# Will this change to a Trainium2 kernel pass its check?

The kernel runs 3 model parts in a row (sdxl, openelm, qwen317) on the 8 cores of one Trainium2 chip. It is written with Tile and Bass and kept as a source tree under src/, which a build step joins into one file. The check builds it, runs it in the instruction-level simulator with the race detector on, and compares the outputs with a reference. The source before the change passes.

## The change

~~~diff
--- a/src/common/exchange.py
+++ b/src/common/exchange.py
@@ -8,17 +8,21 @@
     for dst, src, kind, pattern, sizes in sends:
         inc += cc.remote_dma_broadcast_einops(dst, src, remote_sem=recv, sizes=sizes or None, **{kind: pattern})
     cc.wait_inc(recv, inc, acquire=acquire, block_collective=block)
-def mark(k, cc, sem, delay):
-    cc.remote_sem_update_broadcast(sem, signals=TO_THE_HBM_SIBLING)
-    cc.wait_inc(sem, 1, block_collective=True)
+def mark(k, delay=1, pair=None):
+    if pair:
+        cc, sem = pair
+        cc.remote_sem_update_broadcast(sem, signals=TO_THE_HBM_SIBLING)
+        cc.wait_inc(sem, 1, block_collective=True)
     with section(k, "mark") as s:
         for _ in range(delay):
             s.pool.wait(s.pool, s.pool.did(s.pool.eng.memset(k.t["mark"][:], 0.0)))
         s.finished(s.pool, "mark")
 @contextmanager
-def around(k, groups, stream=None):
-    received = [ap for _, acquire in groups for ap in acquire]
-    with k.tc.collective(replica_groups=ALL, shared_outs=received, sems=len(groups), stream=stream) as cc:
+def around(k, groups, stream=None, output=None):
+    received = [ap for _, acquire in groups for ap in acquire] + ([output[0][:]] if output else [])
+    with k.tc.collective(replica_groups=ALL, shared_outs=received, sems=len(groups) + bool(output), stream=stream) as cc:
+        if output:
+            to_rank_zero(k, cc, [(cc.sems[-1], *output)])
         left = list(zip(cc.sems, groups))
         def send_next():
             recv, (sends, acquire) = left.pop(0)
@@ -31,12 +35,12 @@
         gather(k, cc, cc.sems[1:], pairs, delay)
         if output:
             to_rank_zero(k, cc, [(cc.sems[0], *output)])
-def gather(k, cc, sems, pairs, delay=0):
+def gather(k, cc, sems, pairs, delay=0, block=True):
     counts = [cc.remote_dma_broadcast_einops(dst, src, remote_sem=recv, repeat="R p f -> S p R f") for recv, (dst, src) in zip(sems, pairs)]
     if delay:
-        mark(k, cc, sems[-1], delay)
+        mark(k, delay, (cc, sems[-1]))
     for recv, count, (dst, _) in zip(sems, counts, pairs):
-        cc.wait_inc(recv, count, acquire=[dst], block_collective=True)
+        cc.wait_inc(recv, count, acquire=[dst], block_collective=block)
 def to_rank_zero(k, cc, sends, own=True):
     for rank, arm in arms(k):
         if rank:
--- a/src/common/fold.py
+++ b/src/common/fold.py
@@ -22,8 +22,7 @@
                                      start=first and i == steps[0], stop=last and i == steps[-1])
         counts.append(pe.did(inst))
     return counts
-PIECES = ((0, 2), (2, 5))
-def layer_norm(s, pair, n, gain, bias, xg, xn, st, small, stage, eps, ahead=None, beside=None):
+def layer_norm(s, pair, n, gain, bias, xg, xn, cuts, st, small, stage, eps, ahead=None, beside=None):
     k, pe, act, dve = s.k, s.pe, s.act, s.dve
     bn, mom, tot = st[:, 0:12].rearrange("p (a b) -> p a b", b=6), st[:, 12:14], st[:, 14:18]
     ahead() if ahead else warm(s, 2, stage)
@@ -52,15 +51,15 @@
     dve.wait(dve, dve.did(dve.eng.scalar_tensor_tensor(out=halves(xg[:]), in0=pair[:, :, 0:320], scalar=tot[:, 0:1], in1=halves(gain), op0=Alu.subtract, op1=Alu.mult)))
     beat(s, dve, stage)
     dve.wait(act, a)
-    pieces = [slice(128 * a, 128 * b) for a, b in PIECES]
+    pieces = [slice(128 * a, 128 * b) for a, b in cuts]
     return [dve.did(dve.eng.scalar_tensor_tensor(out=xn[:, c], in0=xg[:, c], scalar=r, in1=bias[:, c], op0=Alu.mult, op1=Alu.add)) for c in pieces]
-def turn(s, xn, ready, outs, banks):
+def turn(s, xn, ready, cuts, outs, banks):
     pe, done = s.pe, []
-    for (a, b), bank, n, lane, out in zip(PIECES, banks, ready, (s.act, s.dve), outs):
+    for (a, b), bank, n, lane, out in zip(cuts, banks, ready, (s.act, s.dve, s.act), outs):
         ps = bank.bitcast(BF16)[:, 0:128 * (b - a)].rearrange("p (j n) -> p j n", j=b - a)
         pe.wait(*n)
         for j in range(a, b):
             inst = pe.eng.transpose(ps[:, j - a, :], xn[:, 128 * j:128 * j + 128], s.k.t["ident"][:, :])
-        done.append(lane.take(pe, pe.did(inst), out, ps.rearrange("p j (c n) -> p j c n", c=2)))
+        done.append((lane, lane.take(pe, pe.did(inst), out, ps.rearrange("p j (c n) -> p j c n", c=2))))
     return done
 
--- a/src/common/outputs.py
+++ b/src/common/outputs.py
@@ -3,9 +3,10 @@
 def own(s, dst, src):
     s.pool.did(s.pool.eng.tensor_copy(dst[:, 0, :], src[:]))
     s.finished(s.pool, dst, src)
-def store(k, rows, last):
-    for rank, _ in arms(k, mybir.EngineType.SP, mybir.EngineType.Activation):
+def store(k, rows, last=False):
+    queues = (k.sp, k.act) if last else (k.sp,)
+    for rank, _ in arms(k, mybir.EngineType.SP, *[mybir.EngineType.Activation] * last):
         if not rank:
-            for i, (out, src) in enumerate(rows + last):
-                (k.act if i > len(rows) else k.sp).dma_start(out=out, in_=src)
+            for i, (out, src) in enumerate(rows):
+                queues[i % len(queues)].dma_start(out=out, in_=src)
 
--- a/src/common/quarter.py
+++ b/src/common/quarter.py
@@ -14,7 +14,7 @@
     width, t = ps.shape[-1], s.k.t
     ss, r, xb = st[:, 0:1], st[:, 1:2], t["rows_bf"][:, 0:width]
     act.wait(pe, n)
-    warm(s, 2, stage)
+    warm(s, 1, stage)
     squares = act.did(act.eng.activation(t["squares"][:, 0:width], ps, Act.Square, accum_out=ss))
     pe.wait(act, squares)
     act.wait(pe, pe.did(pe.eng.matmul(small[:, 0:1], t["pair4"][:, :], ss, start=True, stop=True)))
@@ -24,7 +24,6 @@
     act.wait(act, act.did(act.eng.activation(r, small[:, 0:1], Act.Ln, scale=1.0 / (4 * width), bias=k.eps[eps])))
     beat(s, act, stage)
     dve.wait(act, act.did(act.eng.activation(r, r, Act.Exp, scale=-0.5)))
-    beat(s, act, stage)
     pe.wait(dve, dve.did(dve.eng.tensor_scalar(out=t["diag"][:], in0=t["ident"][:, :], scalar1=r, scalar2=None, op0=Alu.mult)))
     blocks = width // 128
     v = bank[:, 0:width].rearrange("p (j n) -> p j n", j=blocks)
--- a/src/openelm/attn.py
+++ b/src/openelm/attn.py
@@ -1,7 +1,7 @@
 from src.common.arena import BF16
 from src.common.order import section
 from src.common.softmax import divide, exponentials, minus_max
-from src.common.warm import paced, warm
+from src.common.warm import warm
 from src.openelm.config import KEY_HEADS, TOKENS
 from src.openelm.rows import norm_turn
 def attend(s):
@@ -57,19 +57,20 @@
     return pe.did(project(2))
 def sums(t):
     return t.bank("e_attn", "sums")[:, 0:384]
+def start(s):
+    t = s.k.t
+    s.pe.eng.matmul(sums(t), t["identf"][:, :], t["resid"][:, 0:384], start=True, stop=False)
 def run(k):
     t = k.t
     with section(k, "openelm_attn") as s:
         s.early(s.act, t["ste"][:, 20:21], t["e_P"][:, 0, 0:1])
         s.early(s.dve, t["ste"][:, 16:17])
-        s.pe.eng.matmul(sums(t), t["identf"][:, :], t["resid"][:, 0:384], start=True, stop=False)
         warm(s, 2, "e_attn")
-        paced(s, 2, "e_attn")
         n = attend(s)
         counts = norm_turn(s, sums(t), n, [t["e_hSa"][:], t["e_hSb"][:, 0:4, :], t["e_hSb"][:, 4:8, :]], "openelm_g_m", t.bank("e_attn", "small"), t.bank("e_attn", "rows_turned"), "e_attn")
         s.ready(s.dve, counts[0], t["e_hSa"])
         s.ready(s.dve, counts[2], t["e_hSb"])
-        s.finished(s.pe, *(t[x] for x in ("e_qT", "kvR", "ident", "identf", "pair4", "e_mask", "e_v", "e_P", "e_PT", "e_mT", "e_wo", "resid", "rows_bf", "diag", "ste")), *k.pair)
+        s.finished(s.pe, *(t[x] for x in ("e_qT", "kvR", "ident", "pair4", "e_mask", "e_v", "e_P", "e_PT", "e_mT", "e_wo", "rows_bf", "diag", "ste")), *k.pair)
         s.finished(s.act, *(t[x] for x in ("e_P", "ste", "e_PT", "e_mT", "squares", "epsc")), *k.pair)
         s.finished(s.dve, *(t[x] for x in ("e_v", "e_P", "e_PT", "e_mT", "rows_bf", "diag", "ident", "ste", "vecs1", "resid")), *k.pair)
 
--- a/src/openelm/ffn.py
+++ b/src/openelm/ffn.py
@@ -1,10 +1,11 @@
 from src.common.banks import Banks
-from src.common.exchange import all_gather, around, pieces_to_owners
+from src.common.exchange import around, pieces_to_owners
 from src.common.kernel import Act
 from src.common.matmul import gated, partial_sums
 from src.common.order import section
 from src.common.warm import paced, warm
 from src.openelm.config import KT, ROWS, SENT, TOKENS
+from src.qwen317 import rows as intake
 def up(s, banks):
     t, last, first = s.k.t, len(ROWS) - 1, SENT[0]
     pieces_ = [t[f"e_hR{c}"][:].rearrange("p r (i m t) -> p i m r t", i=n, m=2) for c, n in zip("ab", SENT)]
@@ -34,30 +35,29 @@
     t = k.t
     with section(k, "openelm_ffn") as s:
         s.act.eng.preload_act_table(Act.Silu)
-        warm(s, 6, "e_ffn")
-        paced(s, 6, "e_ffn")
+        intake.start(s)
+        warm(s, 3, "e_ffn")
+        paced(s, 5, "e_ffn")
         s.dve.did(s.dve.eng.memset(t["e_hid"][64:128, len(ROWS) - 1, :], 0.0))
         banks = Banks(s, "e_ffn")
         ready = up(s, banks)
         partial_sums(s, banks, lambda a, m: t["e_hid"][:, a, 128 * m:128 * m + 128], lambda a: t["e_wdn"][:, a, :], range(len(ROWS)), ready,
                      pieces(t), (s.act, s.dve, s.act))
-        s.finished(s.pe, "ident", "e_hRa", "e_hRb", "e_wg", "e_wu", "e_wdn", "e_hid")
+        s.finished(s.pe, "ident", "identf", "resid", "e_hRa", "e_hRb", "e_wg", "e_wu", "e_wdn", "e_hid")
         s.finished(s.act, "e_sil", *k.pair)
         s.finished(s.dve, "e_sil", "e_hid", *k.pair)
-def gather(k):
-    all_gather(k, [(k.t["e_hR" + x][:], k.t["e_hS" + x][:].rearrange("p k n -> p (k n)")) for x in "ab"])
+def rows(k):
+    return [(k.t["e_hR" + x][:], k.t["e_hS" + x][:].rearrange("p k n -> p (k n)")) for x in "ab"]
 def exchange(k):
     t = k.t
-    return around(k, pieces_to_owners([(t["e_rsRa"], [(0, t["e_rsS0"])]), (t["e_rsRb"], [(0, t["e_rsS1a"]), (768, t["e_rsS1b"])])]), stream="sums")
-class Total:
-    def __init__(self, s):
-        t = s.k.t
-        self.s, self.p = s, t.bank("q_intake", "sums")[:, 0:384]
-        s.pe.eng.matmul(self.p, t["identf"][:, :], t["resid"][:, 0:384], start=True, stop=False)
-    def take(self):
-        t, pe = self.s.k.t, self.s.pe
-        for m, name in enumerate(("e_rsRa", "e_rsRb")):
-            for q in range(4):
-                inst = pe.eng.matmul(self.p[32 * q:32 * q + 32, :], t["sumE"][:, m].rearrange("p e t -> p (e t)"), t[name][:, 384 * q:384 * q + 384], start=False, stop=m == 1)
-        return self.s.act.take(pe, pe.did(inst), t["y1"][:], self.p)
+    return around(k, pieces_to_owners([(t["e_rsRa"], [(0, t["e_rsS0"])]), (t["e_rsRb"], [(0, t["e_rsS1a"]), (768, t["e_rsS1b"])])]), stream="sums",
+                  output=(t["y0R"], t["y0"]))
+def total(s):
+    t, pe = s.k.t, s.pe
+    p = t.bank("q_intake", "sums")[:, 0:384]
+    pe.eng.matmul(p, t["identf"][:, :], t["resid"][:, 0:384], start=True, stop=False)
+    for m, name in enumerate(("e_rsRa", "e_rsRb")):
+        for q in range(4):
+            inst = pe.eng.matmul(p[32 * q:32 * q + 32, :], t["sumE"][:, m].rearrange("p e t -> p (e t)"), t[name][:, 384 * q:384 * q + 384], start=False, stop=m == 1)
+    return s.act.take(pe, pe.did(inst), t["y1"][:], p)
 
--- a/src/openelm/hand_over.py
+++ b/src/openelm/hand_over.py
@@ -1,6 +1,6 @@
 from src.common.order import section
 from src.common.outputs import own
-from src.openelm import qkv
+from src.openelm import attn, qkv
 from src.openelm.rows import Intake
 from src.sdxl import ffn
 from src.common.warm import paced, warm
@@ -23,7 +23,10 @@
         y0.take()
         kv, q = qkv.project(s, ready)
         qkv.keys(s, kv)
-        qkv.queries(s, q)
+        def next_sums():
+            s.pe.wait(s.dve)
+            attn.start(s)
+        qkv.queries(s, q, next_sums)
         s.finished(s.pe, *(t[x] for x in ("ident", "identf", "pair4", "sumE", "sumO", "lanes7", "rows7", "rsRa", "rsRb", "resid", "rows_bf", "diag", "ste", "e_hT", "e_wq", "e_wkv", "e_rot")), *k.pair)
         s.finished(s.act, *(t[x] for x in ("y0", "hid", "squares", "ste", "epsc", "e_q5", "e_sq")), *k.pair)
         s.finished(s.dve, *(t[x] for x in ("y0", "hid", "rows_bf", "diag", "ident", "ste", "vecs1", "e_hT", "resid", "e_q5", "e_qr", "e_rot", "e_sq", "e_tmp", "e_tab", "e_qT")), *k.pair)
--- a/src/openelm/plan.py
+++ b/src/openelm/plan.py
@@ -4,7 +4,7 @@
              ("kv_turned", (1,), ("small",)), ("q_turned", (2,), ("turned",))],
     "e_attn": [("scores", (0, 1, 2), ()), ("spare", (5,), ()), ("turned", (3, 4, 5), ("spare",)), ("values", (6,), ()), ("sums", (7,), ()),
                ("mixed", (6, 0, 3), ("values", "scores", "turned")), ("small", (1,), ("scores",)), ("rows_turned", (2,), ("scores",))],
-    "e_ffn": [("spare", (7,), ()), ("ring", tuple(range(8)), ("spare",))],
+    "e_ffn": [("picked", (7,), ()), ("spare", (6,), ()), ("ring", tuple(range(7)), ("spare",))],
 }
 REGIONS = [
     ("e_wq", 25600, [128, 12, 768], BF16, "s_ag", "e_in"),
@@ -20,8 +20,8 @@
     ("e_iq", 211072, [128, 1], F32, "s_ag", "s_ffn"),
     ("e_ik", 206080, [128, 256], BF16, "s_ffn", "s_ffn"),
     ("kvR", 125952, [128, 8, 3, 32], BF16, "s_oproj", "e_attn"),
-    ("e_hRa", 150528, [128, 8, 128], BF16, "e_ag", "e_ffn"),
-    ("e_hRb", 152576, [128, 8, 256], BF16, "e_ag", "e_ffn"),
+    ("e_hRa", 127488, [128, 8, 128], BF16, "s_oproj", "e_ffn"),
+    ("e_hRb", 141312, [128, 8, 256], BF16, "s_oproj", "e_ffn"),
     ("e_rsRa", 156672, [128, 1536], BF16, "e_rs", "q_in"),
     ("e_rsRb", 159744, [128, 1536], BF16, "e_rs", "q_in"),
     ("y1R", 61440, [128, 8, 384], BF16, "e_ffn", "end"),
--- a/src/openelm/qkv.py
+++ b/src/openelm/qkv.py
@@ -1,6 +1,6 @@
 from src.common.arena import BF16
 from src.common.kernel import Act, Alu, AX
-from src.common.warm import beat, warm
+from src.common.warm import warm
 from src.openelm.config import EPS
 def project(s, ready):
     t, pe = s.k.t, s.pe
@@ -50,16 +50,17 @@
     m = pe.did(pe.eng.transpose(ps[:, 0:96], t["e_rot"][:, 4:6, :].rearrange("p a n -> p (a n)"), t["ident"][0:96, 0:96]))
     act.wait(pe, m)
     s.ready(act, act.did(act.eng.copy(t["e_kvS"][:], ps[:, 0:96])), t["e_kvS"])
-def queries(s, n):
+def queries(s, n, meanwhile):
     t, pe, act, dve, heads = s.k.t, s.pe, s.act, s.dve, Turn(s, slice(0, 4))
     p = t.pair_of("e_in", "products")[0:96, 0, 0:256]
     a = act.take(pe, n, t["e_q5"][:, 0:4, :], p)
     squares = act.did(act.eng.activation(heads.sq, p, Act.Square))
-    beat(s, act, "e_in", 2)
     dve.wait(act, a)
     turned = heads.products()
     dve.wait(act, squares)
     act.wait(dve, dve.did(dve.eng.tensor_reduce(out=heads.ss, in_=heads.sq, axis=AX.X, op=Alu.add)))
+    meanwhile()
+    warm(s, 2, "e_in")
     pe.wait(dve, heads.scale(turned, heads.rstd()))
     pq = t.bank("e_in", "q_turned")[0:64].bitcast(BF16)[:, 0:384].rearrange("p (g n) -> p g n", g=4)
     for g in range(4):
@@ -67,7 +68,6 @@
     dve.wait(pe, pe.did(inst))
     for j in range(3):
         dve.did(dve.eng.tensor_copy(t["e_qT"][:, j, :].rearrange("p (g e) -> p g e", g=4), pq[:, :, 32 * j:32 * j + 32]))
-    warm(s, 1, "e_in")
 def sends(k):
     t = k.t
     return [(t["kvR"][:].rearrange("p r j e -> p r (j e)"), t["e_kvS"][:], "repeat", "R p f -> S p R f", {})], [t["kvR"][:]]
--- a/src/qwen317/ffn.py
+++ b/src/qwen317/ffn.py
@@ -6,8 +6,6 @@
 from src.common.order import section
 from src.common.outputs import store
 from src.common.warm import paced, warm
-from src.openelm import hand_over
-from src.qwen317 import intake
 from src.qwen317.config import HALF, HIDDEN, KT
 def gains(s):
     t = s.k.t
@@ -83,8 +81,6 @@
     t = k.t
     with k.tc.collective(replica_groups=ALL, shared_outs=[t["q_rsR"][:], t["y2R"][:, 1:8, :]], sems=2) as cc:
         issue(cc, cc.sems[0], [to_owners(t["q_rsR"][:, 512 * n:512 * n + 512], t[f"q_rsS{n}"]) for n in range(4)], [t["q_rsR"][:]])
-        hand_over.own_out(k)
-        intake.own_out(k)
         total(k)
         to_rank_zero(k, cc, [(cc.sems[1], t["y2R"], t["y2R"][:, 0, :])], own=False)
 def total(k):
@@ -110,5 +106,5 @@
         s.finished(pe, k.pair[2], t["pickQ"], t["resid"], t["ident"], t["sumQ"], t["q_rsR"])
 def store_out(k):
     out = k.outs[2].rearrange("(r t) (q f) -> (t q) r f", r=8, q=4)
-    store(k, hand_over.rows_out(k) + intake.rows_out(k), [(out[32 * i:32 * i + 32], k.t["y2R"][32 * i:32 * i + 32]) for i in range(2)])
+    store(k, [(out[32 * i:32 * i + 32], k.t["y2R"][32 * i:32 * i + 32]) for i in range(2)], last=True)
 
--- a/src/qwen317/intake.py
+++ b/src/qwen317/intake.py
@@ -1,11 +1,10 @@
 from src.common.order import section
-from src.common.outputs import own
-from src.common.quarter import Picked, rms_turn
-from src.common.warm import paced, warm
-from src.openelm import ffn
+from src.common.outputs import own, store
+from src.common.quarter import rms_turn
+from src.common.warm import warm
+from src.openelm import ffn, hand_over
+from src.qwen317 import rows
 from src.qwen317.config import EPS
-PIECES = [(0, 0, 0, 0, 384), (0, 384, 1, 0, 128), (1, 0, 1, 128, 256), (1, 256, 2, 0, 256),
-          (2, 0, 2, 256, 128), (2, 128, 3, 0, 384), (3, 0, 0, 0, 384), (3, 384, 1, 0, 128)]
 def run(k):
     t = k.t
     with section(k, "openelm_to_qwen") as s:
@@ -14,28 +13,24 @@
         s.early(s.act, t["squares"][:, 0:1], t["ste"][:, 0:1])
         s.early(dve, t["rows_bf"][:, 0:1], t["diag"][:, 0:1])
         s.seal(s.act)
-        ps, y1 = t.bank("q_intake", "picked"), ffn.Total(s)
-        picked = Picked(s, ps, PIECES)
-        picked.add(lambda q: t["identf"][:, 32 * q:32 * q + 32], lambda q, f: t["resid"][:, f], first=True)
         warm(s, 2, "q_intake")
-        paced(s, 3, "q_intake")
-        n = picked.add(lambda q: t["sumE"][:, 0].rearrange("p e t -> p (e t)"), lambda q, f: t["e_rsRa"][:, 384 * q + f.start:384 * q + f.stop], last=True)
+        ps, n = rows.finish(s)
         v, m = rms_turn(s, ps, n, t["ste"], t.bank("q_intake", "small"), t.bank("q_intake", "turned"), EPS, "q_intake")
         out = t["q_hS"][:].rearrange("p (j q) n -> p j q n", j=4)
         dve.wait(pe, m)
         for j in range(4):
             n = dve.did(dve.eng.tensor_copy(out[:, j], v[:, j, 0:96].rearrange("p (q n) -> p q n", q=3)[:, :, 0:16]))
         s.ready(dve, n, t["q_hS"])
-        s.ready(s.act, y1.take(), t["y1"])
+        s.ready(s.act, ffn.total(s), t["y1"])
         dve.did(dve.eng.tensor_copy(t["resid"][:, 0:512], ps))
-        s.finished(pe, *(t[x] for x in ("e_rsRa", "e_rsRb", "identf", "ident", "sumE", "pair4", "resid", "rows_bf", "diag", "ste")), *k.pair[0:3])
-        s.finished(s.act, *(t[x] for x in ("squares", "ste", "epsc")), *k.pair[0:3])
-        s.finished(dve, *(t[x] for x in ("rows_bf", "diag", "ident", "ste", "resid")), *k.pair[0:3])
-def own_out(k):
+        s.finished(pe, *(t[x] for x in ("e_rsRa", "e_rsRb", "identf", "ident", "sumE", "pair4", "resid", "rows_bf", "diag", "ste")), *k.pair)
+        s.finished(s.act, *(t[x] for x in ("squares", "ste", "epsc")), *k.pair)
+        s.finished(dve, *(t[x] for x in ("rows_bf", "diag", "ident", "ste", "resid")), *k.pair)
+def store_out(k):
+    t = k.t
+    hand_over.own_out(k)
     with section(k, "own_y1") as s:
-        own(s, k.t["y1R"], k.t["y1"])
-def rows_out(k):
-    t = k.t
+        own(s, t["y1R"], t["y1"])
     out = k.outs[1].rearrange("(h r v) (q f) -> q h v r f", h=2, r=8, q=4)
-    return [(out[q, h], t["y1R"][32 * q + 16 * h:32 * q + 16 * h + 16]) for q in range(4) for h in range(2)]
+    store(k, hand_over.rows_out(k) + [(out[q, h], t["y1R"][32 * q + 16 * h:32 * q + 16 * h + 16]) for q in range(4) for h in range(2)])
 
--- a/src/qwen317/plan.py
+++ b/src/qwen317/plan.py
@@ -1,13 +1,13 @@
 from src.common.arena import F32, BF16
 BANKS = {
-    "q_intake": [("sums", (0,), ()), ("picked", (2,), ()), ("small", (3,), ()), ("turned", (4,), ()), ("spare", (5,), ())],
+    "q_intake": [("sums", (0,), ()), ("small", (3,), ()), ("turned", (4,), ()), ("spare", (5,), ())],
     "q_ffn": [("gated", (0, 1, 2, 3), ()), ("turned", (4, 5), ()), ("spare", (7,), ()), ("down", (6, 7, 0, 1), ("gated", "spare"))],
     "q_sum": [("sums", (2, 3), ()), ("spare", (4,), ())],
 }
 REGIONS = [
     *((f"q_wg{i}", 12288 * i, [128, 8, 768], BF16, "s_rs", "q_ffn") for i in range(2)),
     *((f"q_wu{i}", 24576 + 12288 * i, [128, 8, 768], BF16, "e_ag", "q_ffn") for i in range(2)),
-    *((f"q_wdn{a}", 105472 + 12288 * a, [128, 3, 2048], BF16, "e_ag", "q_ffn") for a in range(2)),
+    *((f"q_wdn{a}", 105472 + 12288 * a, [128, 3, 2048], BF16, "e_rs", "q_ffn") for a in range(2)),
     ("pickQ", 211136, [128, 64], F32, "s_ffn", "q_sum"),
     ("q_hR", 147456, [128, 8, 192], BF16, "q_ag", "q_ffn"),
     ("q_rsR", 156672, [128, 2048], BF16, "q_rs", "q_sum"),
--- /dev/null
+++ b/src/qwen317/rows.py
@@ -0,0 +1,12 @@
+from src.common.quarter import Picked
+PIECES = [(0, 0, 0, 0, 384), (0, 384, 1, 0, 128), (1, 0, 1, 128, 256), (1, 256, 2, 0, 256),
+          (2, 0, 2, 256, 128), (2, 128, 3, 0, 384), (3, 0, 0, 0, 384), (3, 384, 1, 0, 128)]
+def picked(s):
+    return Picked(s, s.k.t.bank("e_ffn", "picked"), PIECES)
+def start(s):
+    t = s.k.t
+    picked(s).add(lambda q: t["identf"][:, 32 * q:32 * q + 32], lambda q, f: t["resid"][:, f], first=True)
+def finish(s):
+    t, p = s.k.t, picked(s)
+    return p.ps, p.add(lambda q: t["sumE"][:, 0].rearrange("p e t -> p (e t)"), lambda q, f: t["e_rsRa"][:, 384 * q + f.start:384 * q + f.stop], last=True)
+
--- a/src/schedule.py
+++ b/src/schedule.py
@@ -37,7 +37,7 @@
         with cross.exchange(k) as exchange:
             rows.first(k)
             exchange.rows()
-            stream.go("gate1", "up0", got=["h2Ra", "h2Rb"])
+            stream.go("gate1", "up0", got=["h2Ra", "h2Rb"], behind=True)
             cross.run(k)
             exchange.sums()
             stream.go("up1", sent=["coS0", "coS1"], got=["coR0", "coR1"])
@@ -47,20 +47,20 @@
             stream.go("down0", "down1", "e_qkv", "e_wo0", "e_wo1", "e_gate", sent=["h3Sa"])
             ffn.run(k)
             exchange.hidden_sums()
-            stream.go("e_wo2", "e_up", *q("gate", 0, 1), sent=["rsS0", "rsS1", "rsS2", "rsS3a", "rsS3b"])
+            stream.go("e_wo2", "e_up", sent=["rsS0", "rsS1", "rsS2", "rsS3a", "rsS3b"])
             hand_over.run(k)
             exchange.keys()
-            exchange.output()
-        stream.go("e_down", *q("gate", 1, 3), sent=["e_kvS"])
-        e_attn.run(k)
-        e_ffn.gather(k)
-        stream.go(*q("gate", 3, 8), *q("up", 0, 3), sent=["e_hSa", "e_hSb"])
+            stream.go("e_down", *q("gate", 0, 2), sent=["e_kvS"])
+            e_attn.run(k)
+            exchange.next_gather()
         with e_ffn.exchange(k):
+            stream.go(*q("gate", 2, 8), *q("up", 0, 2), sent=["e_hSa", "e_hSb"])
             e_ffn.run(k)
-        stream.go(*q("up", 3, 7), sent=["e_rsS0", "e_rsS1a", "e_rsS1b"])
+        stream.go(*q("up", 2, 6), sent=["e_rsS0", "e_rsS1a", "e_rsS1b"])
         q_intake.run(k)
         q_ffn.gather(k)
-        stream.go(*q("up", 7, 8), *q("down", 0, 4), behind=True)
+        stream.go(*q("up", 6, 8), *q("down", 0, 4), behind=True)
+        q_intake.store_out(k)
         q_ffn.run(k)
         q_ffn.exchange(k)
         q_ffn.store_out(k)
--- a/src/sdxl/config.py
+++ b/src/sdxl/config.py
@@ -7,5 +7,6 @@
 BLOCKS = 5
 CKV = 160
 HIDDEN = 5
-ROWS_SENT = (0, 1, 5, 6), (2, 3, 4, 7, 8, 9)
+PAIR_CUTS, GATHER_CUTS = ((0, 3), (3, 5)), ((0, 1), (1, 3), (3, 5))
+PAIR_TILES, GATHER_TILES = ([[5 * c + j for c in range(2) for j in range(a, b)] for a, b in cuts] for cuts in (PAIR_CUTS, GATHER_CUTS))
 
--- a/src/sdxl/cross.py
+++ b/src/sdxl/cross.py
@@ -1,15 +1,15 @@
 from contextlib import contextmanager
 from src.common.arena import BF16
-from src.common.exchange import beside, gather, issue, to_rank_zero, to_sibling
-from src.common.fold import PIECES, project
+from src.common.exchange import beside, gather, issue, mark, to_sibling
+from src.common.fold import project
 from src.common.order import section
 from src.common.softmax import divide, exponentials, minus_max
 from src.common.warm import warm
-from src.openelm import qkv as e_qkv
+from src.openelm import ffn as e_ffn, qkv as e_qkv
 from src.sdxl import ffn
-from src.sdxl.config import BLOCKS, ROWS_SENT, SCALE
+from src.sdxl.config import BLOCKS, PAIR_CUTS, PAIR_TILES, SCALE
 GROUPS = ((0, 0, 3), (0, 3, 2), (1, 0, 3), (1, 3, 2))
-TILES = [kk for piece in ROWS_SENT for kk in piece]
+TILES = [kk for piece in PAIR_TILES for kk in piece]
 def turn_keys(s):
     t, pe, act = s.k.t, s.pe, s.act
     view = t.bank("rows", "keys_turned").bitcast(BF16).rearrange("p (k n) -> p k n", k=8)[:, 0:BLOCKS, :]
@@ -30,7 +30,7 @@
     def queries(self, g, lane):
         s, t, (side, first, n) = self.s, self.s.k.t, GROUPS[g]
         ps = t.bank("cross", "queries", g).rearrange("p (b n) -> p b n", b=8)
-        piece = lambda kk: next((x, kk % 5 - a) for x, (a, b) in zip("ab", PIECES) if a <= kk % 5 < b)
+        piece = lambda kk: next((x, kk % 5 - a) for x, (a, b) in zip("ab", PAIR_CUTS) if a <= kk % 5 < b)
         rows = lambda kk: t[("h2S", "h2R")[side] + piece(kk)[0]][:, kk // 5, piece(kk)[1], :]
         for b in range(n):
             for kk in TILES:
@@ -132,20 +132,21 @@
         self.k, self.cc = k, cc
     def rows(self):
         to_sibling(self.k, self.cc, self.cc.sems[0:1], [(self.k.t["h2R" + x], self.k.t["h2S" + x]) for x in "ab"])
+        mark(self.k)
     def sums(self):
         to_sibling(self.k, self.cc, self.cc.sems[1:2], [(self.k.t[f"coR{b}"], self.k.t[f"coS{b}"]) for b in range(2)])
     def gather(self):
-        gather(self.k, self.cc, self.cc.sems[2:4], ffn.rows(self.k))
+        gather(self.k, self.cc, self.cc.sems[2:5], ffn.rows(self.k))
     def hidden_sums(self):
-        for recv, (sends, acquire) in zip(self.cc.sems[4:6], ffn.sums(self.k)):
+        for recv, (sends, acquire) in zip(self.cc.sems[5:7], ffn.sums(self.k)):
             issue(self.cc, recv, sends, acquire)
     def keys(self):
-        issue(self.cc, self.cc.sems[6], *e_qkv.sends(self.k))
-    def output(self):
-        to_rank_zero(self.k, self.cc, [(self.cc.sems[7], self.k.t["y0R"], self.k.t["y0"])])
+        issue(self.cc, self.cc.sems[7], *e_qkv.sends(self.k))
+    def next_gather(self):
+        gather(self.k, self.cc, self.cc.sems[8:10], e_ffn.rows(self.k), block=False)
 @contextmanager
 def exchange(k):
-    names = "h2Ra", "h2Rb", "coR0", "coR1", "h3Ra", "h3Rb", "rsRa", "rsRb", "kvR", "y0R"
-    with beside(k, [k.t[n][:] for n in names], 8) as cc:
+    names = "h2Ra", "h2Rb", "coR0", "coR1", "h3Ra", "h3Rb", "h3Rc", "rsRa", "rsRb", "kvR", "e_hRa", "e_hRb"
+    with beside(k, [k.t[n][:] for n in names], 10) as cc:
         yield Exchange(k, cc)
 
--- a/src/sdxl/ffn.py
+++ b/src/sdxl/ffn.py
@@ -8,12 +8,12 @@
 from src.common.setup import ROWS7
 from src.common.warm import paced, warm
 from src.openelm import tables
-from src.sdxl.config import HIDDEN, ROWS_SENT
+from src.sdxl.config import GATHER_TILES, HIDDEN
 def pieces(t):
     return [(m, 0, t[f"rsS{m}"]) for m in range(3)] + [(3, 0, t["rsS3a"]), (3, 640, t["rsS3b"])]
 def up(s, banks):
     t, rows = s.k.t, {}
-    for name, tiles_ in zip(("h3Ra", "h3Rb"), ROWS_SENT):
+    for name, tiles_ in zip(("h3Ra", "h3Rb", "h3Rc"), GATHER_TILES):
         view = t[name][:].rearrange("p r (k m t) -> p k m r t", k=len(tiles_), m=4)
         rows |= {kk: view[:, i] for i, kk in enumerate(tiles_)}
     gates, ups, done, order = {}, {}, {-2: 0, -1: 0}, list(rows)
@@ -26,7 +26,7 @@
         if n:
             out[i] = q, ps, n
     ahead = 8 - HIDDEN
-    for steps in ROWS_SENT[:-1]:
+    for steps in GATHER_TILES[:-1]:
         for i in range(HIDDEN):
             product(gates, t["s_wg"], i, steps)
             if i < ahead:
@@ -35,9 +35,9 @@
         done[i] = gated(s, banks, gates[i], ups[i], t["gel"][:, i % 2, :], done[i - 2], t["hid"][:, i, :], Act.Gelu_apprx_tanh,
                         vec(s.k, "sdxl_b_gate", i), vec(s.k, "sdxl_b_up", i))
     for i in range(HIDDEN):
-        product(gates, t["s_wg"], i, ROWS_SENT[-1])
+        product(gates, t["s_wg"], i, GATHER_TILES[-1])
         if i < ahead:
-            product(ups, t["s_wu"], i, ROWS_SENT[-1])
+            product(ups, t["s_wu"], i, GATHER_TILES[-1])
             hidden(i)
     for i in range(ahead, HIDDEN):
         product(ups, t["s_wu"], i)
@@ -58,11 +58,11 @@
         ready = up(s, banks)
         partial_sums(s, banks, lambda i, m: t["hid"][:, i, 128 * m:128 * m + 128], lambda i: t["s_wdn"][:, i, :], range(HIDDEN), ready,
                      pieces(t), (s.dve, s.act, s.act))
-        s.finished(s.pe, "ident", "vstage1", "h3Ra", "h3Rb", "s_wg", "s_wu", "s_wdn", "hid")
+        s.finished(s.pe, "ident", "vstage1", "h3Ra", "h3Rb", "h3Rc", "s_wg", "s_wu", "s_wdn", "hid")
         s.finished(s.act, "gel", "vecs1", *k.pair)
         s.finished(s.dve, "gel", "hid", "vecs1", *k.pair)
 def rows(k):
-    return [(k.t["h3R" + x][:], k.t["h3S" + x][:].rearrange("p c j n -> p (c j n)")) for x in "ab"]
+    return [(k.t["h3R" + x][:], k.t["h3S" + x][:].rearrange("p c j n -> p (c j n)")) for x in "abc"]
 def sums(k):
     t = k.t
     return pieces_to_owners([(t["rsRa"], [(1280 * m, t[f"rsS{m}"]) for m in range(3)]), (t["rsRb"], [(0, t["rsS3a"]), (640, t["rsS3b"])])])
--- a/src/sdxl/loads.py
+++ b/src/sdxl/loads.py
@@ -15,8 +15,8 @@
         out["w" + n] = [(dst, dst[:, a:b, :], w[:, a:b, :]) for a, b in zip(cuts, cuts[1:])]
     for n in ("gate", "up"):
         dst, w = t["s_w" + n[0]], tiles(ins["sdxl_w_" + n])
-        for i in range(2):
-            out[f"{n}{i}"] = [(dst, dst[:, 5 * i:5 * i + 5, :], w[:, 5 * i:5 * i + 5, :])]
+        for i, (a, b) in enumerate(((0, 7), (7, 10))):
+            out[f"{n}{i}"] = [(dst, dst[:, a:b, :], w[:, a:b, :])]
     for i, load in enumerate(in_columns(t["s_wdn"], t["s_wdn"][:], tiles(ins["sdxl_w_down"]))):
         out[f"down{i}"] = [load]
     return out
--- a/src/sdxl/plan.py
+++ b/src/sdxl/plan.py
@@ -5,7 +5,7 @@
     "attn": [("scores", (0, 1), ()), ("turned", (2, 3), ()), ("mixed", (4, 4, 4), ()), ("spare", (7,), ()), ("product", (6,), ()),
              ("out0", (5, 7, 6), ("product", "spare")), ("out1", (0, 1, 3, 2), ("scores", "turned")), ("idle", (4,), ("mixed",))],
     "rows": [("sums", (0, 1), ()), ("spread", (2, 3, 4, 5), ()), ("small", (2,), ("spread",)),
-             ("turned", (3, 2), ("spread", "small")), ("keys_turned", (7,), ()), ("next", (4, 5), ("spread",)), ("spare", (6,), ())],
+             ("keys_turned", (7,), ()), ("turned", (3, 2, 7), ("spread", "small", "keys_turned")), ("next", (4, 5), ("spread",)), ("spare", (6,), ())],
     "cross": [("next", (4, 5), ()), ("queries", (6, 7, 6, 7), ()), ("scores", (0, 1, 2, 3), ()), ("spare", (7,), ("queries",)),
               ("turned", (0, 1, 2, 3), ("scores",)), ("mixed", (6, 7, 6, 7), ("queries", "spare")), ("theirs", (2, 3), ("turned",))],
     "ffn": [("spare", (7,), ()), ("vectors", (6,), ()), ("ring", tuple(range(8)), ("spare", "vectors"))],
@@ -29,9 +29,8 @@
     ("norm4", 25600, [128, 4, 640], BF16, "s_rows", "s_rows"),
     ("xg", 105472, [128, 640], F32, "s_rows", "s_rows"),
     *((f"opR{m}", 37120 + 2560 * m, [128, 1280], BF16, "s_self", "s_oproj") for m in range(2)),
-    ("ckvR", 141312, [128, 8, 320], BF16, "s_self", "s_rows"),
-    ("h3Ra", 146432, [128, 8, 256], BF16, "s_oproj", "s_ffn"),
-    ("h3Rb", 150528, [128, 8, 384], BF16, "s_oproj", "s_ffn"),
+    ("ckvR", 141312, [128, 8, 320], BF16, "s_self", "s_mix"),
+    *((f"h3R{c}", a, [128, 8, 128 * n], BF16, "s_oproj", "s_ffn") for c, a, n in (("a", 146432, 1), ("b", 148480, 2), ("c", 152576, 2))),
     ("rsRa", 156672, [128, 3840], BF16, "s_oproj", "e_in"),
     ("rsRb", 164352, [128, 1280], BF16, "s_oproj", "e_in"),
     ("y0R", 166912, [128, 8, 640], BF16, "s_oproj", "end"),
@@ -54,8 +53,8 @@
     ("ckT", 92160 + 1280, [128, 5, 128], BF16, "s_rows", "s_rows"),
     ("c_xn", 94720, [128, 640], BF16, "s_rows", "s_rows"),
     *((f"{n}H", 90880 + 1280 * i, [128, 640], BF16, "s_oproj", "s_rows") for i, n in enumerate(("ck", "cv"))),
-    *((f"h2{x}a", 85760 + 1280 * i, [128, 2, 2, 64], BF16, "s_rows", "s_rows") for i, x in enumerate("SR")),
-    *((f"h2{x}b", 86272 + 1280 * i, [128, 2, 3, 64], BF16, "s_rows", "s_rows") for i, x in enumerate("SR")),
+    *((f"h2{x}a", 85760 + 1280 * i, [128, 2, 3, 64], BF16, "s_rows", "s_rows") for i, x in enumerate("SR")),
+    *((f"h2{x}b", 86528 + 1280 * i, [128, 2, 2, 64], BF16, "s_rows", "s_rows") for i, x in enumerate("SR")),
     *((f"co{x}{b}", 88320 + 640 * (2 * i + b), [128, 320], BF16, "s_rows", "s_rows") for i, x in enumerate("SR") for b in range(2)),
     ("cqT", 96000, [128, 10, 64], BF16, "s_rows", "s_rows"),
     ("cmT", 97280, [128, 10, 64], BF16, "s_rows", "s_rows"),
@@ -63,8 +62,7 @@
     ("cPT", 101120, [128, 10, 128], BF16, "s_rows", "s_rows"),
     ("stc", 103680, [128, 32], F32, "s_rows", "s_rows"),
     ("f_xn", 103808, [128, 640], BF16, "s_rows", "s_rows"),
-    ("h3Sa", 139776, [128, 2, 2, 64], BF16, "s_rows", "s_ag"),
-    ("h3Sb", 140288, [128, 2, 3, 64], BF16, "s_rows", "s_ag"),
+    *((f"h3S{c}", a, [128, 2, n, 64], BF16, "s_rows", "s_ag") for c, a, n in (("a", 139776, 1), ("b", 140032, 2), ("c", 140544, 2))),
     ("hid", 187392, [128, 5, 512], BF16, "s_ffn", "s_ffn"),
     ("gel", 192512, [128, 2, 512], BF16, "s_ffn", "s_ffn"),
     *((f"rsS{m}", 194560 + 2560 * m, [128, 1280], BF16, "s_ffn", "s_rs") for m in range(3)),
--- a/src/sdxl/rows.py
+++ b/src/sdxl/rows.py
@@ -2,12 +2,12 @@
 from src.common.order import section
 from src.common.warm import warm
 from src.sdxl import cross
-from src.sdxl.config import EPS
-def norm(s, sums, n, i, xn, pieces, **shadow):
+from src.sdxl.config import EPS, GATHER_CUTS, PAIR_CUTS
+def norm(s, sums, n, i, xn, cuts, pieces, **shadow):
     t = s.k.t
-    n = layer_norm(s, sums, n, t["norm4"][:, 2 * i, :], t["norm4"][:, 2 * i + 1, :], t["xg"], xn, t["stl"], t.bank("rows", "small"), "rows", EPS, **shadow)
-    n = turn(s, xn, [(s.dve, m) for m in n], [x[:].rearrange("p c j n -> p j c n") for x in pieces], t.banks("rows", "turned"))
-    for lane, m, x in zip((s.act, s.dve), n, pieces):
+    n = layer_norm(s, sums, n, t["norm4"][:, 2 * i, :], t["norm4"][:, 2 * i + 1, :], t["xg"], xn, cuts, t["stl"], t.bank("rows", "small"), "rows", EPS, **shadow)
+    n = turn(s, xn, [(s.dve, m) for m in n], cuts, [x[:].rearrange("p c j n -> p j c n") for x in pieces], t.banks("rows", "turned"))
+    for (lane, m), x in zip(n, pieces):
         s.ready(lane, m, x)
 def spread(s):
     t, put = s.k.t, []
@@ -40,7 +40,7 @@
         start_from(s, again, t["xr"], t["turnX"], 0)
         add_row(s, again, 1)
         n = add_partial(s, sums)
-        norm(s, sums, n, 0, t["c_xn"], (t["h2Sa"], t["h2Sb"]), ahead=lambda: add_partial(s, again, last=False),
+        norm(s, sums, n, 0, t["c_xn"], PAIR_CUTS, (t["h2Sa"], t["h2Sb"]), ahead=lambda: add_partial(s, again, last=False),
              beside=lambda: cross.turn_keys(s))
         s.finished(s.pe, "opR0", "opR1", "sumF", "xr", "turnX", "rows7", "lanes7", "ident", "pair2", "ckH", "c_xn", "stl", *k.pair)
         s.seal(s.act, s.dve)
@@ -54,10 +54,10 @@
         s.early(s.act, t["cmT"][:, 1, 0:1])
         for b in range(2):
             counts.append(s.pe.did(s.pe.eng.matmul(sums[:, b, 0:320], t["ident"][:, :], t[f"coR{b}"][:], start=False, stop=True)))
-        norm(s, sums, counts, 1, t["f_xn"], (t["h3Sa"], t["h3Sb"]))
+        norm(s, sums, counts, 1, t["f_xn"], GATHER_CUTS, (t["h3Sa"], t["h3Sb"], t["h3Sc"]))
         s.dve.did(s.dve.eng.tensor_copy(halves(t["resid"][:]), sums[:, :, 0:320]))
         s.finished(s.pe, "coR0", "coR1", "ident", "pair2", "f_xn", "stl", *k.pair[1:])
         s.seal(s.act)
-        s.finished(s.act, "stl", "epsc", "cmT", k.pair[1])
+        s.finished(s.act, "stl", "epsc", "cmT", k.pair[1], k.pair[3])
         s.finished(s.dve, "resid", "norm4", "xg", "stl", "f_xn", "cmT", *k.pair[1:3])
 
~~~

## Review

The diff splits the qwen Picked sums into rows.start, run inside openelm_ffn, and rows.finish, run inside openelm_to_qwen, each building its own Picked object. What does Picked in src/common/quarter.py keep between the two add calls, and which start and stop flags does it set per bank?

~~~text
$ cat -n src/common/quarter.py | sed -n '1,60p'
1	from src.common.kernel import Act, Alu
2	from src.common.warm import beat, warm
3	class Picked:
4	    def __init__(self, s, ps, pieces):
5	        self.s, self.ps, self.pieces = s, ps, pieces
6	    def add(self, lhs, rhs, first=False, last=False):
7	        quarters = [piece[0] for piece in self.pieces]
8	        for i, (q, a, rows, f, n) in enumerate(self.pieces):
9	            start, stop = first and q not in quarters[:i], last and q not in quarters[i + 1:]
10	            inst = self.s.pe.eng.matmul(self.ps[32 * q:32 * q + 32, a:a + n], lhs(rows), rhs(rows, slice(f, f + n)), start=start, stop=stop)
11	        return self.s.pe.did(inst) if last else None
12	def rms_turn(s, ps, n, st, small, bank, eps, stage):
13	    k, pe, act, dve = s.k, s.pe, s.act, s.dve
14	    width, t = ps.shape[-1], s.k.t
15	    ss, r, xb = st[:, 0:1], st[:, 1:2], t["rows_bf"][:, 0:width]
16	    act.wait(pe, n)
17	    warm(s, 2, stage)
18	    squares = act.did(act.eng.activation(t["squares"][:, 0:width], ps, Act.Square, accum_out=ss))
19	    pe.wait(act, squares)
20	    act.wait(pe, pe.did(pe.eng.matmul(small[:, 0:1], t["pair4"][:, :], ss, start=True, stop=True)))
21	    dve.wait(act, squares)
22	    dve.did(dve.eng.tensor_copy(xb, ps))
23	    warm(s, 1, stage)
24	    act.wait(act, act.did(act.eng.activation(r, small[:, 0:1], Act.Ln, scale=1.0 / (4 * width), bias=k.eps[eps])))
25	    beat(s, act, stage)
26	    dve.wait(act, act.did(act.eng.activation(r, r, Act.Exp, scale=-0.5)))
27	    beat(s, act, stage)
28	    pe.wait(dve, dve.did(dve.eng.tensor_scalar(out=t["diag"][:], in0=t["ident"][:, :], scalar1=r, scalar2=None, op0=Alu.mult)))
29	    blocks = width // 128
30	    v = bank[:, 0:width].rearrange("p (j n) -> p j n", j=blocks)
31	    for j in range(blocks):
32	        inst = pe.eng.matmul(v[:, j, :], xb[:, j:width:blocks], t["diag"][:], start=True, stop=True)
33	    return v, pe.did(inst)
~~~

Picked keeps no counts: first sets start for the first piece per quarter, last sets stop, and only the last call counts. Lines 17 to 28 mix warm and beat calls around the Ln and Exp steps, and the diff removes the beat of line 27. What do the section class's finished, early, seal and ready calls do in src/common/order.py?

~~~text
$ cat -n src/common/order.py | sed -n '1,80p'
1	from contextlib import contextmanager
2	from concourse import mybir
3	class Lane:
4	    def __init__(self, name, eng, sem):
5	        self.name, self.eng, self.sem = name, eng, sem
6	        self.start()
7	    def start(self):
8	        self.n, self.seen = 0, {}
9	    def did(self, inst):
10	        inst.then_inc(self.sem, 1)
11	        self.n += 1
12	        return self.n
13	    def wait(self, lane, n=None):
14	        n = lane.n if n is None else n
15	        if self.seen.get(lane.name, 0) < n:
16	            self.eng.wait_ge(lane.sem, n)
17	            self.seen[lane.name] = n
18	    def copy(self, out, src, scale=None):
19	        if self.name == "act":
20	            return self.did(self.eng.copy(out, src) if scale is None else self.eng.activation(out, src, mybir.ActivationFunctionType.Copy, scale=scale))
21	        if scale is None:
22	            return self.did(self.eng.tensor_copy(out, src))
23	        return self.did(self.eng.tensor_scalar(out=out, in0=src, scalar1=scale, scalar2=None, op0=mybir.AluOpType.mult))
24	    def take(self, pe, n, out, src, scale=None):
25	        self.wait(pe, n)
26	        return self.copy(out, src, scale)
27	class Section:
28	    def __init__(self, k, done):
29	        self.k, self.done, self.last, self.sealed = k, done, [], []
30	        self.pe, self.act, self.dve, self.pool = (k.lanes[n] for n in ("pe", "act", "dve", "pool"))
31	        for lane in k.lanes.values():
32	            lane.start()
33	    def ready(self, lane, n, *tensors):
34	        self.done.setdefault((lane.sem, n), []).extend(t[:] for t in tensors)
35	    def finished(self, lane, *tensors):
36	        self.last.append((lane, [self.k.t[t] if isinstance(t, str) else t for t in tensors]))
37	    def early(self, lane, *parts):
38	        for part in parts:
39	            if lane.name == "act":
40	                lane.did(lane.eng.copy(part, self.k.t["epsc"][0:part.shape[0], 0:1]))
41	            else:
42	                lane.did(lane.eng.memset(part, 0.0))
43	        lane.wait(lane)
44	    def touch(self, bank, *tensors):
45	        for t in tensors:
46	            col = self.k.t[t][:, 0, 0:1]
47	            self.pe.eng.matmul(bank[0:1, 0:1], col, col, start=True, stop=True)
48	    def seal(self, *lanes):
49	        self.sealed += lanes
50	    def close(self):
51	        for lane in self.sealed:
52	            mark = self.k.t["seal_" + lane.name]
53	            lane.did(lane.eng.copy(mark[:], self.k.t["epsc"][0:1, 0:1]) if lane.name == "act" else lane.eng.memset(mark[:], 0.0))
54	            self.finished(lane, mark)
55	        for lane, tensors in self.last:
56	            self.ready(lane, lane.n, *tensors)
57	@contextmanager
58	def section(k, name):
59	    done = {}
60	    with k.tc.tile_critical(name=name, done=done):
61	        s = Section(k, done)
62	        yield s
63	        s.close()
~~~

Lane.wait skips a wait already seen, and every section restarts all counts, so order rests on explicit waits inside it. Hazards to follow: the removed beat and changed warm calls, bank 7 now live from e_ffn to q_intake and e_in to e_attn, e_hRa and e_hRb placed from s_oproj, ckvR shortened, semaphores 4 to 9, and output in around. What do warm, beat and paced wait on and write?

~~~text
$ cat -n src/common/warm.py | sed -n '1,60p'
1	def warm(s, n, stage, use="spare", cut=1):
2	    ident, width = s.k.t["ident"], 4 // cut
3	    moving = ident[:, :].unsqueeze(1).broadcast_to([128, width, 128])
4	    bank = s.k.t.bank(stage, use)[:, 0:128 * width]
5	    for _ in range(n * cut):
6	        s.pe.eng.matmul(bank, ident[:, :], moving, start=True, stop=True)
7	def beat(s, lane, stage, n=1, use="spare"):
8	    s.pe.wait(lane)
9	    warm(s, n, stage, use)
10	def paced(s, n, stage, use="spare"):
11	    t, act, before = s.k.t, s.act, [0, 0]
12	    for i in range(n):
13	        act.wait(act, before.pop(0))
14	        before.append(act.n + 1)
15	        act.did(act.eng.copy(t["pace"][:, 256 * (i % 2):256 * (i % 2) + 256], t["epsc"][0:1, 0:1].broadcast_to([1, 256])))
16	        beat(s, act, stage, use=use)
17	    s.finished(act, "pace", "epsc")
~~~

The memory hazard comes from the plan hunks, which give byte addresses and stages for each region. Which regions and banks, with which stage spans, are listed in src/openelm/plan.py?

~~~text
$ grep -rnE '\[(128|64|96|32|[0-9]+), .*(F32|BF16), "|STAGES|"e_in":|"e_attn":' src/openelm/plan.py
3:    "e_in": [("picked", (0,), ()), ("small", (1,), ()), ("turned", (2,), ()), ("spare", (3,), ()), ("products", (4, 5), ()), ("sums", (6, 7), ()),
5:    "e_attn": [("scores", (0, 1, 2), ()), ("spare", (5,), ()), ("turned", (3, 4, 5), ("spare",)), ("values", (6,), ()), ("sums", (7,), ()),
10:    ("e_wq", 25600, [128, 12, 768], BF16, "s_ag", "e_in"),
11:    ("e_wkv", 44032, [128, 2, 12, 192], BF16, "s_ag", "e_in"),
12:    ("e_wo", 53248, [128, 6, 1536], BF16, "s_ag", "e_attn"),
13:    ("e_wg", 71680, [128, 12, 448], BF16, "s_ag", "e_ffn"),
14:    ("e_wu", 82432, [128, 12, 448], BF16, "s_rs", "e_ffn"),
15:    ("e_wdn", 93184, [128, 4, 1536], BF16, "s_ag", "e_ffn"),
16:    ("e_tab", 207360, [96, 4, 5, 32], F32, "s_ffn", "e_in"),
17:    ("e_mask", 209920, [128, 256], BF16, "s_ffn", "e_attn"),
18:    ("e_cs", 210688, [96, 2, 32], BF16, "s_ag", "s_ffn"),
19:    ("e_g", 210816, [96, 2, 64], BF16, "s_ag", "s_ffn"),
20:    ("e_iq", 211072, [128, 1], F32, "s_ag", "s_ffn"),
21:    ("e_ik", 206080, [128, 256], BF16, "s_ffn", "s_ffn"),
22:    ("kvR", 125952, [128, 8, 3, 32], BF16, "s_oproj", "e_attn"),
23:    ("e_hRa", 150528, [128, 8, 128], BF16, "e_ag", "e_ffn"),
24:    ("e_hRb", 152576, [128, 8, 256], BF16, "e_ag", "e_ffn"),
25:    ("e_rsRa", 156672, [128, 1536], BF16, "e_rs", "q_in"),
26:    ("e_rsRb", 159744, [128, 1536], BF16, "e_rs", "q_in"),
27:    ("y1R", 61440, [128, 8, 384], BF16, "e_ffn", "end"),
28:    ("ste", 132352, [128, 32], F32, "e_in", "q_in"),
29:    ("rows_bf", 177152, [128, 512], BF16, "e_in", "q_in"),
30:    ("squares", 193536, [128, 512], BF16, "e_in", "q_in"),
31:    ("diag", 211392, [128, 128], BF16, "e_in", "q_in"),
32:    ("e_hT", 178176, [128, 12, 32], BF16, "e_in", "e_in"),
33:    ("e_q5", 179200, [96, 5, 64], F32, "e_in", "e_in"),
34:    ("e_qr", 186880, [96, 5, 64], F32, "e_in", "e_in"),
35:    ("e_tmp", 180480, [96, 4, 5, 32], F32, "e_in", "e_in"),
36:    ("e_rot", 183040, [96, 6, 64], BF16, "e_in", "e_in"),
37:    ("e_kvS", 183808, [128, 96], BF16, "e_in", "e_kv"),
38:    ("e_qT", 184064, [64, 3, 128], BF16, "e_in", "e_attn"),
39:    ("e_v", 184832, [128, 3, 2, 64], BF16, "e_attn", "e_attn"),
40:    ("e_P", 185600, [128, 3, 256], BF16, "e_attn", "e_attn"),
41:    ("e_sq", 185600, [96, 5, 64], F32, "e_in", "e_in"),
42:    ("e_PT", 187392, [128, 3, 2, 128], BF16, "e_attn", "e_attn"),
43:    ("e_mT", 188928, [128, 6, 32], BF16, "e_attn", "e_attn"),
44:    ("e_hSa", 189440, [128, 4, 32], BF16, "e_attn", "e_ag"),
45:    ("e_hSb", 189696, [128, 8, 32], BF16, "e_attn", "e_ag"),
46:    ("e_hid", 190208, [128, 4, 256], BF16, "e_ffn", "e_ffn"),
47:    ("e_sil", 192512, [128, 2, 256], BF16, "e_ffn", "e_ffn"),
(43 lines in all)
~~~

beat makes PE wait for a lane and then writes the spare bank. The plan puts e_in sums in banks 6 and 7 and e_attn sums in 7, and gives the stage spans of each openelm region. Now the ring of e_ffn drops from 8 banks to 7: how many banks does up in src/openelm/ffn.py hold at once?

~~~text
$ cat -n src/openelm/ffn.py | sed -n '8,64p'
8	def up(s, banks):
9	    t, last, first = s.k.t, len(ROWS) - 1, SENT[0]
10	    pieces_ = [t[f"e_hR{c}"][:].rearrange("p r (i m t) -> p i m r t", i=n, m=2) for c, n in zip("ab", SENT)]
11	    h = [piece[:, i] for piece, n in zip(pieces_, SENT) for i in range(n)]
12	    inside = [[(0, w, 128 * a)] for a in range(last) for w in ("e_wg", "e_wu")] + [[(0, "e_wg", 384), (64, "e_wu", 384)]]
13	    taken = [banks.take() for _ in inside]
14	    def product(b, steps):
15	        n = 128 // len(inside[b])
16	        for i in steps:
17	            for p, w, col in inside[b]:
18	                inst = s.pe.eng.matmul(taken[b][1][p:p + n, 0:TOKENS], t[w][:, 3 * (i % 4) + i // 4, col:col + n], h[i],
19	                                       start=i == 0, stop=i == KT - 1)
20	        return s.pe.did(inst) if steps[-1] == KT - 1 else None
21	    for b in range(len(inside)):
22	        product(b, range(first))
23	    done, rest = {-2: 0, -1: 0}, range(first, KT)
24	    for a in range(last):
25	        gate, up_ = ((taken[b][0], taken[b][1][:, 0:TOKENS], product(b, rest)) for b in (2 * a, 2 * a + 1))
26	        done[a] = gated(s, banks, gate, up_, t["e_sil"][:, a % 2, :], done[a - 2], t["e_hid"][:, a, :], Act.Silu)
27	    (q, ps), n = taken[-1], product(len(inside) - 1, rest)
28	    done[last] = gated(s, banks, (q, ps[0:64, 0:TOKENS], n), (q, ps[64:128, 0:TOKENS], n), t["e_sil"][64:128, last % 2, :], done[last - 2],
29	                       t["e_hid"][0:64, last, :], Act.Silu)
30	    return {a: (s.dve, done[a]) for a in range(last + 1)}
31	def pieces(t):
32	    return [(0, 0, t["e_rsS0"]), (1, 0, t["e_rsS1a"]), (1, 768, t["e_rsS1b"])]
33	def run(k):
34	    t = k.t
35	    with section(k, "openelm_ffn") as s:
36	        s.act.eng.preload_act_table(Act.Silu)
37	        warm(s, 6, "e_ffn")
38	        paced(s, 6, "e_ffn")
39	        s.dve.did(s.dve.eng.memset(t["e_hid"][64:128, len(ROWS) - 1, :], 0.0))
40	        banks = Banks(s, "e_ffn")
41	        ready = up(s, banks)
42	        partial_sums(s, banks, lambda a, m: t["e_hid"][:, a, 128 * m:128 * m + 128], lambda a: t["e_wdn"][:, a, :], range(len(ROWS)), ready,
43	                     pieces(t), (s.act, s.dve, s.act))
44	        s.finished(s.pe, "ident", "e_hRa", "e_hRb", "e_wg", "e_wu", "e_wdn", "e_hid")
45	        s.finished(s.act, "e_sil", *k.pair)
46	        s.finished(s.dve, "e_sil", "e_hid", *k.pair)
47	def gather(k):
48	    all_gather(k, [(k.t["e_hR" + x][:], k.t["e_hS" + x][:].rearrange("p k n -> p (k n)")) for x in "ab"])
49	def exchange(k):
50	    t = k.t
51	    return around(k, pieces_to_owners([(t["e_rsRa"], [(0, t["e_rsS0"])]), (t["e_rsRb"], [(0, t["e_rsS1a"]), (768, t["e_rsS1b"])])]), stream="sums")
52	class Total:
53	    def __init__(self, s):
54	        t = s.k.t
55	        self.s, self.p = s, t.bank("q_intake", "sums")[:, 0:384]
56	        s.pe.eng.matmul(self.p, t["identf"][:, :], t["resid"][:, 0:384], start=True, stop=False)
57	    def take(self):
58	        t, pe = self.s.k.t, self.s.pe
59	        for m, name in enumerate(("e_rsRa", "e_rsRb")):
60	            for q in range(4):
61	                inst = pe.eng.matmul(self.p[32 * q:32 * q + 32, :], t["sumE"][:, m].rearrange("p e t -> p (e t)"), t[name][:, 384 * q:384 * q + 384], start=False, stop=m == 1)
62	        return self.s.act.take(pe, pe.did(inst), t["y1"][:], self.p)
~~~

The plan lines leave open who last uses e_in bank 7 and who writes resid before attn.start, which the diff calls inside hand_over. In src/openelm/hand_over.py, where is resid written, relative to queries?

~~~text
$ cat -n src/openelm/hand_over.py | sed -n '1,50p'
1	from src.common.order import section
2	from src.common.outputs import own
3	from src.openelm import qkv
4	from src.openelm.rows import Intake
5	from src.sdxl import ffn
6	from src.common.warm import paced, warm
7	def run(k):
8	    t = k.t
9	    with section(k, "sdxl_to_openelm") as s:
10	        s.act.eng.preload_act_table_set("natural_log_exp_and_others")
11	        s.early(s.act, t["hid"][:, 0, 0:1], t["squares"][:, 0:1], t["ste"][:, 0:1], t["e_q5"][:, 0, 0:1])
12	        s.early(s.dve, t["hid"][:, 1, 0:1], t["rows_bf"][:, 0:1], t["diag"][:, 0:1], t["e_hT"][:, 0, 0:1], t["e_q5"][:, 4, 0:1], t["e_qr"][:, 4, 0:1], t["e_tmp"][:, 0, 0, 0:1], t["e_rot"][:, 0, 0:1])
13	        s.act.wait(s.dve)
14	        s.seal(s.act)
15	        y0, rows = ffn.Total(s), Intake(s)
16	        paced(s, 2, "e_in")
17	        for m in range(3):
18	            rows.add(m, "rsRa", 1280 * m)
19	        y0.first()
20	        n = rows.add(3, "rsRb", 0, last=True)
21	        y0.last()
22	        ready = rows.norm(n)
23	        y0.take()
24	        kv, q = qkv.project(s, ready)
25	        qkv.keys(s, kv)
26	        qkv.queries(s, q)
27	        s.finished(s.pe, *(t[x] for x in ("ident", "identf", "pair4", "sumE", "sumO", "lanes7", "rows7", "rsRa", "rsRb", "resid", "rows_bf", "diag", "ste", "e_hT", "e_wq", "e_wkv", "e_rot")), *k.pair)
28	        s.finished(s.act, *(t[x] for x in ("y0", "hid", "squares", "ste", "epsc", "e_q5", "e_sq")), *k.pair)
29	        s.finished(s.dve, *(t[x] for x in ("y0", "hid", "rows_bf", "diag", "ident", "ste", "vecs1", "e_hT", "resid", "e_q5", "e_qr", "e_rot", "e_sq", "e_tmp", "e_tab", "e_qT")), *k.pair)
30	def own_out(k):
31	    with section(k, "own_y0") as s:
32	        own(s, k.t["y0R"], k.t["y0"])
33	def rows_out(k):
34	    t = k.t
35	    out = k.outs[0].rearrange("(h r u) (c f) -> c h u r f", h=2, r=8, c=2)
36	    return [(out[c, h], t["y0R"][64 * c + 32 * h:64 * c + 32 * h + 32]) for c in range(2) for h in range(2)]
~~~

Regions carry byte offsets and stage names. Where in src/common are pair and bank defined, and what does Banks keep?

~~~text
$ grep -rnE 's_mix|k\.pair|pair =|def bank|def pair_of|class |self\.ring|ring|STAGES|"q_ag"|seen|free|tc\.tile' src/common
src/common/quarter.py:3:class Picked:
src/common/arena.py:5:class Arena:
src/common/arena.py:10:        self.pair = [nc.alloc_psum_tensor(f"pair{i}", [128, 2, 512], F32) for i in range(4)]
src/common/arena.py:19:    def banks(self, stage, use):
src/common/arena.py:21:    def bank(self, stage, use, i=0):
src/common/arena.py:23:    def pair_of(self, stage, use, i=0):
src/common/banks.py:1:class Banks:
src/common/banks.py:3:        order = s.k.t.uses[stage]["ring"]
src/common/banks.py:4:        self.s, self.order, self.i, self.free = s, list(order), 0, {}
src/common/banks.py:8:        if q in self.free:
src/common/banks.py:9:            self.s.pe.wait(*self.free[q])
src/common/banks.py:10:        return q, self.s.k.pair[q // 2][:, q % 2, :]
src/common/banks.py:12:        self.free[q] = (lane, n)
src/common/stream.py:11:class Stream:
src/common/stream.py:29:        with k.tc.tile_critical(name="stream_" + steps[0], done=done):
src/common/order.py:3:class Lane:
src/common/order.py:8:        self.n, self.seen = 0, {}
src/common/order.py:15:        if self.seen.get(lane.name, 0) < n:
src/common/order.py:17:            self.seen[lane.name] = n
src/common/order.py:27:class Section:
src/common/order.py:60:    with k.tc.tile_critical(name=name, done=done):
src/common/setup.py:17:    with k.tc.tile_critical(name=name, done={(sem, 16 * len(loads)): [t[:] for t in tensors.values()]}):
src/common/matmul.py:9:def gated(s, banks, gate, up, tmp, free, out, func, gate_bias=None, up_bias=None):
src/common/matmul.py:12:    act.wait(dve, free)
src/common/kernel.py:7:class Kernel:
src/common/kernel.py:12:        self.pair = self.t.pair
~~~

Seven products fill the seven ring banks, and banks.py waits only on freed ones. In the printed hand_over lines no resid write shows; that part stays open. A new hazard: total now reads resid on PE after rms_turn, just before a DVE copy overwrites resid. In src/qwen317/intake.py, which waits stand before that copy?

~~~text
$ grep -rnE . src/qwen317/intake.py
1:from src.common.order import section
2:from src.common.outputs import own
3:from src.common.quarter import Picked, rms_turn
4:from src.common.warm import paced, warm
5:from src.openelm import ffn
6:from src.qwen317.config import EPS
7:PIECES = [(0, 0, 0, 0, 384), (0, 384, 1, 0, 128), (1, 0, 1, 128, 256), (1, 256, 2, 0, 256),
8:          (2, 0, 2, 256, 128), (2, 128, 3, 0, 384), (3, 0, 0, 0, 384), (3, 384, 1, 0, 128)]
9:def run(k):
10:    t = k.t
11:    with section(k, "openelm_to_qwen") as s:
12:        pe, dve = s.pe, s.dve
13:        s.act.eng.preload_act_table_set("natural_log_exp_and_others")
14:        s.early(s.act, t["squares"][:, 0:1], t["ste"][:, 0:1])
15:        s.early(dve, t["rows_bf"][:, 0:1], t["diag"][:, 0:1])
16:        s.seal(s.act)
17:        ps, y1 = t.bank("q_intake", "picked"), ffn.Total(s)
18:        picked = Picked(s, ps, PIECES)
19:        picked.add(lambda q: t["identf"][:, 32 * q:32 * q + 32], lambda q, f: t["resid"][:, f], first=True)
20:        warm(s, 2, "q_intake")
21:        paced(s, 3, "q_intake")
22:        n = picked.add(lambda q: t["sumE"][:, 0].rearrange("p e t -> p (e t)"), lambda q, f: t["e_rsRa"][:, 384 * q + f.start:384 * q + f.stop], last=True)
23:        v, m = rms_turn(s, ps, n, t["ste"], t.bank("q_intake", "small"), t.bank("q_intake", "turned"), EPS, "q_intake")
24:        out = t["q_hS"][:].rearrange("p (j q) n -> p j q n", j=4)
25:        dve.wait(pe, m)
26:        for j in range(4):
27:            n = dve.did(dve.eng.tensor_copy(out[:, j], v[:, j, 0:96].rearrange("p (q n) -> p q n", q=3)[:, :, 0:16]))
28:        s.ready(dve, n, t["q_hS"])
29:        s.ready(s.act, y1.take(), t["y1"])
30:        dve.did(dve.eng.tensor_copy(t["resid"][:, 0:512], ps))
31:        s.finished(pe, *(t[x] for x in ("e_rsRa", "e_rsRb", "identf", "ident", "sumE", "pair4", "resid", "rows_bf", "diag", "ste")), *k.pair[0:3])
32:        s.finished(s.act, *(t[x] for x in ("squares", "ste", "epsc")), *k.pair[0:3])
33:        s.finished(dve, *(t[x] for x in ("rows_bf", "diag", "ident", "ste", "resid")), *k.pair[0:3])
34:def own_out(k):
35:    with section(k, "own_y1") as s:
36:        own(s, k.t["y1R"], k.t["y1"])
37:def rows_out(k):
38:    t = k.t
39:    out = k.outs[1].rearrange("(h r v) (q f) -> q h v r f", h=2, r=8, q=4)
40:    return [(out[q, h], t["y1R"][32 * q + 16 * h:32 * q + 16 * h + 16]) for q in range(4) for h in range(2)]
~~~

Where does lib/concourse name the race detector or happens-before order?

~~~text
$ grep -rnE 'race.?detect|happens.before|vector.clock|RaceCond|detect_race' lib/concourse
(library or docs, not printed)
~~~

attn.start also reads resid early. Which lines of src name resid?

~~~text
$ grep -rnE resid src
src/sdxl/rows.py:58:        s.dve.did(s.dve.eng.tensor_copy(halves(t["resid"][:]), sums[:, :, 0:320]))
src/sdxl/rows.py:62:        s.finished(s.dve, "resid", "norm4", "xg", "stl", "f_xn", "cmT", *k.pair[1:3])
src/sdxl/plan.py:27:    ("resid", 133376, [128, 640], F32, "s_oproj", "end"),
src/sdxl/ffn.py:73:        start_from(s, self.p, t["resid"], t["identf"], ROWS7.index("b_down"))
src/qwen317/intake.py:19:        picked.add(lambda q: t["identf"][:, 32 * q:32 * q + 32], lambda q, f: t["resid"][:, f], first=True)
src/qwen317/intake.py:30:        dve.did(dve.eng.tensor_copy(t["resid"][:, 0:512], ps))
src/qwen317/intake.py:31:        s.finished(pe, *(t[x] for x in ("e_rsRa", "e_rsRb", "identf", "ident", "sumE", "pair4", "resid", "rows_bf", "diag", "ste")), *k.pair[0:3])
src/qwen317/intake.py:33:        s.finished(dve, *(t[x] for x in ("rows_bf", "diag", "ident", "ste", "resid")), *k.pair[0:3])
src/qwen317/ffn.py:99:            pe.eng.matmul(p[0:64, b, 0:256], t["pickQ"][:, :], t["resid"][:, 256 * b:256 * b + 256], start=True, stop=False)
src/qwen317/ffn.py:110:        s.finished(pe, k.pair[2], t["pickQ"], t["resid"], t["ident"], t["sumQ"], t["q_rsR"])
src/common/fold.py:6:def start_from(s, pair, resid, ident, bias):
src/common/fold.py:8:        s.pe.eng.matmul(pair[:, b, 0:320], ident[:, :], resid[:, 320 * b:320 * b + 320], start=True, stop=False)
src/openelm/attn.py:65:        s.pe.eng.matmul(sums(t), t["identf"][:, :], t["resid"][:, 0:384], start=True, stop=False)
src/openelm/attn.py:72:        s.finished(s.pe, *(t[x] for x in ("e_qT", "kvR", "ident", "identf", "pair4", "e_mask", "e_v", "e_P", "e_PT", "e_mT", "e_wo", "resid", "rows_bf", "diag", "ste")), *k.pair)
src/openelm/attn.py:74:        s.finished(s.dve, *(t[x] for x in ("e_v", "e_P", "e_PT", "e_mT", "rows_bf", "diag", "ident", "ste", "vecs1", "resid")), *k.pair)
src/openelm/rows.py:15:    dve.did(dve.eng.tensor_copy(t["resid"][:, 0:384], ps))
src/openelm/rows.py:23:        self.picked.add(lambda c: t["identf"][:, 64 * c + 1:64 * c + 64:2], lambda c, f: t["resid"][:, f], first=True)
src/openelm/hand_over.py:27:        s.finished(s.pe, *(t[x] for x in ("ident", "identf", "pair4", "sumE", "sumO", "lanes7", "rows7", "rsRa", "rsRb", "resid", "rows_bf", "diag", "ste", "e_hT", "e_wq", "e_wkv", "e_rot")), *k.pair)
src/openelm/hand_over.py:29:        s.finished(s.dve, *(t[x] for x in ("y0", "hid", "rows_bf", "diag", "ident", "ste", "vecs1", "e_hT", "resid", "e_q5", "e_qr", "e_rot", "e_sq", "e_tmp", "e_tab", "e_qT")), *k.pair)
src/openelm/ffn.py:56:        s.pe.eng.matmul(self.p, t["identf"][:, :], t["resid"][:, 0:384], start=True, stop=False)
~~~

The intake listing shows a DVE wait, line 25 on count m of rms_turn, ahead of the resid copy at line 30. The listing of lib/concourse pointed to race_detector.pyi, lines 2 to 141, but did not settle happens-before against time. What does that stub say decides a race?

~~~text
$ cat -n lib/concourse/race_detector.pyi | sed -n '1,80p'
(library or docs, not printed)
~~~

Whether attn.start reads resid after its last write in hand_over hangs on src/openelm/rows.py line 15, which the resid listing printed. What order do the lines around it give between that DVE copy, the PE reads and the norm?

~~~text
$ cat -n src/openelm/rows.py | sed -n '1,40p'
1	from src.common.consts import vec
2	from src.common.kernel import Alu
3	from src.common.quarter import Picked, rms_turn
4	from src.common.setup import ROWS7
5	from src.openelm.config import EPS, KT, OWN
6	PIECES = [(0, 0, 0, 0, 384), (1, 0, 0, 384, 256), (1, 256, 1, 0, 128), (2, 0, 1, 128, 384), (3, 0, 1, 512, 128), (3, 128, 0, 0, 256)]
7	def norm_turn(s, ps, n, outs, gain, small, bank, stage=None):
8	    t, dve, third = s.k.t, s.dve, KT // 3
9	    v, m = rms_turn(s, ps, n, t["ste"], small, bank, EPS, stage)
10	    dve.wait(s.pe, m)
11	    counts = []
12	    for j, out in enumerate(outs):
13	        g = vec(s.k, gain, third * j, third).unsqueeze(2).broadcast_to([128, third, OWN])
14	        counts.append(dve.did(dve.eng.tensor_tensor(out=out, in0=v[:, j, :].rearrange("p (q n) -> p q n", q=4), in1=g, op=Alu.mult)))
15	    dve.did(dve.eng.tensor_copy(t["resid"][:, 0:384], ps))
16	    return counts
17	class Intake:
18	    def __init__(self, s):
19	        self.s, t = s, s.k.t
20	        self.ps = t.bank("e_in", "picked")
21	        self.picked = Picked(s, self.ps, PIECES)
22	        b = ROWS7.index("b_down")
23	        self.picked.add(lambda c: t["identf"][:, 64 * c + 1:64 * c + 64:2], lambda c, f: t["resid"][:, f], first=True)
24	        self.picked.add(lambda c: t["lanes7"][:, b, 64 * c:64 * c + 32], lambda c, f: t["rows7"][:, f])
25	    def add(self, m, name, at, last=False):
26	        t = self.s.k.t
27	        return self.picked.add(lambda c: t["sumO"][:, m, :], lambda c, f: t[name][:, at + 640 * c + f.start:at + 640 * c + f.stop], last=last)
28	    def norm(self, n):
29	        t = self.s.k.t
30	        return norm_turn(self.s, self.ps[:, 0:384], n, [t["e_hT"][:, a:a + 4, :] for a in (0, 4, 8)], "openelm_g_a", t.bank("e_in", "small"), t.bank("e_in", "turned"), "e_in")
~~~

The lines of the stub that were read do not show the rule for SBUF. rows.py line 15 writes resid in norm_turn, before project and queries, so the PE wait on DVE in next_sums covers the read of attn.start. The late resid read in total has no such wait. Does the check report it as a race?

## Verdict

1. The change replaces ffn.Total with total(s). The matmul of identf with resid[:, 0:384] on PE moves from before picked.add (intake.py 17, ffn.py 56) to after rms_turn.
2. Before, it preceded matmul m (quarter.py 31-33) on PE, so dve.wait(pe, m) at intake.py 25 covered it before DVE wrote resid[:, 0:512] at line 30.
3. Now PE issues it after m. DVE still waits on m alone; the four copies at 26-27 add no wait. Lane.wait (order.py 13-17) waits for the count given, and total makes ACT, not DVE, wait for PE. PE reads columns 0 to 383 while DVE may overwrite 0 to 511: write after read, unordered. This weighs most and likely fires.
4. attn.start: openelm/rows.py 15 writes resid before queries, and next_sums waits for DVE, so this read is ordered. Use of bank 7 by y0.take stays open, likely covered by the same wait for DVE.
5. Ring of e_ffn: seven products (ffn.py 12-13) fit banks 0-6, and picked keeps bank 7.
6. Removed beat: PE still waits for DVE, which waited for the ACT Exp (quarter.py 26-28), so diag is ordered.
7. Open: ckvR's end at s_mix, other tiles under e_hRa and e_hRb, semaphores in beside, stream order, the new output send. None was read through; each weighs less than the race shown.

Forecast: data race.

## The check

~~~text
tile_stack_sdxl_openelm_qwen317.py: 42 modules, 1954 lines
E   concourse.bass_interp.WorkerRaceCondition: Worker process crashed during simulation: 1 (exit code 1), 2 (exit code 1), 3 (exit code 1), 4 (exit code 1), 6 (exit code 1), 7 (exit code 1), 8 (exit code 1)
E   Worker 1 raised bass_rust.RaceCondition: Single-core race (core 0)
E   WRITE(timed_kernel/resid_131) without proper synchronization with prior op READ(timed_kernel/resid_131) which is PE instruction #1151, but this WRITE is only synchronized with PE instructions through #1150.
E   Prior Instruction I-6697 :  PE Matmult out=[dt.float32@pair0_set:[[1024, 128], [1, 384]]] in=[dt.float32@timed_kernel/resid_131_set:[[640, 128], [1, 384]], dt.float32@timed_kernel/identf_114_set:[[128, 128], [1, 128]]] start_tensor_calc=True stop_tensor_calc=False tile_size=(128, 128) tile_position=(0, 0)  layer=timed_kernel
E   Current Instruction I-6708 : DVE TensorCopy wait:S[DMAHOSTGEN0_88]>=128 out=[dt.float32@timed_kernel/resid_131_set:[[640, 128], [1, 512]]] in=[dt.float32@pair3_set+512:[[1024, 128], [1, 512]]]  update:S[lane_dve]++1 layer=timed_kernel
E   Prior READ AP: PhysicalAccessPattern(ap=[[640, 128], [1, 384]], offset=0, dtype=dt.float32, dynamic_ap_info=None, memref='timed_kernel/resid_131', memsetref='timed_kernel/resid_131_set', shape_register=None, bass_ap=None)
E   Current WRITE AP: PhysicalAccessPattern(ap=[[640, 128], [1, 512]], offset=0, dtype=dt.float32, dynamic_ap_info=None, memref='timed_kernel/resid_131', memsetref='timed_kernel/resid_131_set', shape_register=None, bass_ap=None)
E   Shadow view of prior READ:1386
E   Shadow view of current WRITE:2042
E   Prior Instruction Traceback:
E     File "test_sim_stack_sdxl_openelm_qwen317.py", line 1161, in test_tile_stack_sdxl_openelm_qwen317
E       _rtest()
E     File "test_sim_stack_sdxl_openelm_qwen317.py", line 867, in test_tile_stack_sdxl_openelm_qwen317
E       _ret = tile_stack_sdxl_openelm_qwen317_kernel(tc, ins, outs)
E     File "src/main.py:14, in tile_stack_sdxl_openelm_qwen317_kernel
E       schedule__run(common_kernel__Kernel(tc, ins, outs, schedule__STEPS))
E     File "src/schedule.py:60, in schedule__run
E       qwen317_intake__run(k)
E     File "src/qwen317/intake.py:24, in qwen317_intake__run
E       s.ready(s.act, openelm_ffn__total(s), t["y1"])
E     File "src/openelm/ffn.py:58, in openelm_ffn__total
E       pe.eng.matmul(p, t["identf"][:, :], t["resid"][:, 0:384], start=True, stop=False)
E   Current Instruction Traceback:
E     File "test_sim_stack_sdxl_openelm_qwen317.py", line 1161, in test_tile_stack_sdxl_openelm_qwen317
E       _rtest()
E     File "test_sim_stack_sdxl_openelm_qwen317.py", line 867, in test_tile_stack_sdxl_openelm_qwen317
E       _ret = tile_stack_sdxl_openelm_qwen317_kernel(tc, ins, outs)
E     File "src/main.py:14, in tile_stack_sdxl_openelm_qwen317_kernel
E       schedule__run(common_kernel__Kernel(tc, ins, outs, schedule__STEPS))
E     File "src/schedule.py:60, in schedule__run
E       qwen317_intake__run(k)
E     File "src/qwen317/intake.py:25, in qwen317_intake__run
E       dve.did(dve.eng.tensor_copy(t["resid"][:, 0:512], ps))
E   caused by RuntimeError: in instruction I-6708: OpDebugInfo(OpDebugInfoData { op_name: None, tensorizer_id: None, filename: Some("tile_stack_sdxl_openelm_qwen317.py"), lineno: Some(1238), bass_funcname: Some("qwen317_intake__run"), kernel_name: Some("test_tile_stack_sdxl_openelm_qwen317:timed_kernel"), 
E   (The other workers' errors are in this exception's `raised`, and on stderr.)
1 failed
~~~

## Finding the cause

The DVE copy at intake.py line 25 is ordered only through PE instruction 1150, and the matmul of total at ffn.py line 58 is 1151. In the changed src/qwen317/intake.py, which names and exact lines surround that copy, so that a wait can stand directly before it?

~~~text
$ cat -n src/qwen317/intake.py | sed -n '8,36p'
8	def run(k):
9	    t = k.t
10	    with section(k, "openelm_to_qwen") as s:
11	        pe, dve = s.pe, s.dve
12	        s.act.eng.preload_act_table_set("natural_log_exp_and_others")
13	        s.early(s.act, t["squares"][:, 0:1], t["ste"][:, 0:1])
14	        s.early(dve, t["rows_bf"][:, 0:1], t["diag"][:, 0:1])
15	        s.seal(s.act)
16	        warm(s, 2, "q_intake")
17	        ps, n = rows.finish(s)
18	        v, m = rms_turn(s, ps, n, t["ste"], t.bank("q_intake", "small"), t.bank("q_intake", "turned"), EPS, "q_intake")
19	        out = t["q_hS"][:].rearrange("p (j q) n -> p j q n", j=4)
20	        dve.wait(pe, m)
21	        for j in range(4):
22	            n = dve.did(dve.eng.tensor_copy(out[:, j], v[:, j, 0:96].rearrange("p (q n) -> p q n", q=3)[:, :, 0:16]))
23	        s.ready(dve, n, t["q_hS"])
24	        s.ready(s.act, ffn.total(s), t["y1"])
25	        dve.did(dve.eng.tensor_copy(t["resid"][:, 0:512], ps))
26	        s.finished(pe, *(t[x] for x in ("e_rsRa", "e_rsRb", "identf", "ident", "sumE", "pair4", "resid", "rows_bf", "diag", "ste")), *k.pair)
27	        s.finished(s.act, *(t[x] for x in ("squares", "ste", "epsc")), *k.pair)
28	        s.finished(dve, *(t[x] for x in ("rows_bf", "diag", "ident", "ste", "resid")), *k.pair)
29	def store_out(k):
30	    t = k.t
31	    hand_over.own_out(k)
32	    with section(k, "own_y1") as s:
33	        own(s, t["y1R"], t["y1"])
34	    out = k.outs[1].rearrange("(h r v) (q f) -> q h v r f", h=2, r=8, q=4)
35	    store(k, hand_over.rows_out(k) + [(out[q, h], t["y1R"][32 * q + 16 * h:32 * q + 16 * h + 16]) for q in range(4) for h in range(2)])
~~~

A wait before the copy must name a count that covers the read in total. In the changed src/openelm/ffn.py, which matmul of total carries the PE count, and does any wait inside total make PE depend on DVE?

~~~text
$ cat -n src/openelm/ffn.py | sed -n '33,63p'
33	    return [(0, 0, t["e_rsS0"]), (1, 0, t["e_rsS1a"]), (1, 768, t["e_rsS1b"])]
34	def run(k):
35	    t = k.t
36	    with section(k, "openelm_ffn") as s:
37	        s.act.eng.preload_act_table(Act.Silu)
38	        intake.start(s)
39	        warm(s, 3, "e_ffn")
40	        paced(s, 5, "e_ffn")
41	        s.dve.did(s.dve.eng.memset(t["e_hid"][64:128, len(ROWS) - 1, :], 0.0))
42	        banks = Banks(s, "e_ffn")
43	        ready = up(s, banks)
44	        partial_sums(s, banks, lambda a, m: t["e_hid"][:, a, 128 * m:128 * m + 128], lambda a: t["e_wdn"][:, a, :], range(len(ROWS)), ready,
45	                     pieces(t), (s.act, s.dve, s.act))
46	        s.finished(s.pe, "ident", "identf", "resid", "e_hRa", "e_hRb", "e_wg", "e_wu", "e_wdn", "e_hid")
47	        s.finished(s.act, "e_sil", *k.pair)
48	        s.finished(s.dve, "e_sil", "e_hid", *k.pair)
49	def rows(k):
50	    return [(k.t["e_hR" + x][:], k.t["e_hS" + x][:].rearrange("p k n -> p (k n)")) for x in "ab"]
51	def exchange(k):
52	    t = k.t
53	    return around(k, pieces_to_owners([(t["e_rsRa"], [(0, t["e_rsS0"])]), (t["e_rsRb"], [(0, t["e_rsS1a"]), (768, t["e_rsS1b"])])]), stream="sums",
54	                  output=(t["y0R"], t["y0"]))
55	def total(s):
56	    t, pe = s.k.t, s.pe
57	    p = t.bank("q_intake", "sums")[:, 0:384]
58	    pe.eng.matmul(p, t["identf"][:, :], t["resid"][:, 0:384], start=True, stop=False)
59	    for m, name in enumerate(("e_rsRa", "e_rsRb")):
60	        for q in range(4):
61	            inst = pe.eng.matmul(p[32 * q:32 * q + 32, :], t["sumE"][:, m].rearrange("p e t -> p (e t)"), t[name][:, 384 * q:384 * q + 384], start=False, stop=m == 1)
62	    return s.act.take(pe, pe.did(inst), t["y1"][:], p)
~~~

The lines show the copy at intake.py line 25 with no wait after total, and in total the last matmul carries the count while the code holds no PE wait on DVE. The patch adds one DVE wait on the current PE count directly before the copy. Is that order enough for the check?

The message names a write after read on resid: the DVE copy at src/qwen317/intake.py line 25 writes columns 0 to 511 while PE instruction 1151, the identf matmul at src/openelm/ffn.py line 58, reads columns 0 to 383. The copy is ordered through PE instruction 1150, which fits the count m of rms_turn awaited at line 20. The change turned the constructor of Total, which issued this matmul before the picked sums and so before m, into total, called at line 24 after rms_turn. ACT waits for the last matmul of total; DVE does not. A DVE wait on the current PE count orders the copy after the read. No line of total makes PE wait for DVE, so this adds no cycle there.

~~~diff
--- a/src/qwen317/intake.py
+++ b/src/qwen317/intake.py
@@ -22,6 +22,7 @@
             n = dve.did(dve.eng.tensor_copy(out[:, j], v[:, j, 0:96].rearrange("p (q n) -> p q n", q=3)[:, :, 0:16]))
         s.ready(dve, n, t["q_hS"])
         s.ready(s.act, ffn.total(s), t["y1"])
+        dve.wait(pe)
         dve.did(dve.eng.tensor_copy(t["resid"][:, 0:512], ps))
         s.finished(pe, *(t[x] for x in ("e_rsRa", "e_rsRb", "identf", "ident", "sumE", "pair4", "resid", "rows_bf", "diag", "ste")), *k.pair)
         s.finished(s.act, *(t[x] for x in ("squares", "ste", "epsc")), *k.pair)
~~~

The race on resid should disappear, because the last matmul of total follows the identf matmul on PE and DVE now waits for its count. The check likely passes; the placements and semaphores left open in the review could still show a second fault.

~~~text
tile_stack_sdxl_openelm_qwen317.py: 42 modules, 1955 lines
Relative error of output 0 in the simulator: 4.930e-03
Relative error of output 1 in the simulator: 6.193e-03
Relative error of output 2 in the simulator: 7.274e-03
1 passed
~~~

## Why

The change moved the PE matmul of identf that reads columns 0 to 383 of resid from the constructor of ffn.Total, called before rms_turn, into total in src/openelm/ffn.py, called after it. In src/qwen317/intake.py DVE awaited the PE count m of rms_turn, and no later PE count, before overwriting columns 0 to 511. The failed run reports this write as ordered through PE instruction 1150, while the matmul is 1151. With dve.wait(pe) before the copy as the only further edit, the check passed.

In these runs the DVE overwrite of resid failed where it awaited m and the PE read was issued after m; it held with the read issued before m, as before the change, and with a wait on the later PE count, as in the version that passed.

Read before the verdict: src/common/quarter.py:1-60, src/common/order.py:1-80, src/common/warm.py:1-60, src/openelm/ffn.py:8-64, src/openelm/hand_over.py:1-50, lib/concourse/race_detector.pyi:1-80, src/openelm/rows.py:1-40.
